# Will this change to a Trainium2 kernel pass its check?

The kernel runs 3 model parts in a row (unet, mamba780, pythia1b) on the 8 cores of one Trainium2 chip. It is written with Tile and Bass and kept as a source tree under src/, which a build step joins into one file. The check builds it, runs it in the instruction-level simulator with the race detector on, and compares the outputs with a reference. The source before the change passes.

## The change

~~~diff
--- a/src/schedule.py
+++ b/src/schedule.py
@@ -153,10 +153,8 @@
     k.sp.wait_ge(k.sem("mg.r24"), 64)
     stream.issue(k, pythia.L_PO, pythia.out(k) + pythia.down(k, 0) + pythia.down(k, 1))
     m_output.sum24(k, b[6])
-    rows.partial_send(k, 0)
     rows.partial_pe(k, 5, b[1], (k.sem("mg.t"), 3))
     rows.copy(k, 5, b[1])
-    rows.partial_send(k, 1)
     p_norm.mean(k, b[6][:, 312:336])
     rows.partial_pe(k, 6, b[2], (k.sem("mg.t"), 4))
     rows.copy(k, 6, b[2])
@@ -172,13 +170,15 @@
         p_qkv.project(k, i, out)
     rows.copy(k, 7, b[7])
     rows.copy(k, 8, b[5])
-    rows.partial_send(k, 2)
-    on_rank0_wait(k, "un.rows", GAIN, "y0.ok")
     k.pe.wait_ge(*rows.copied(k, 3))
     p_qkv.finish(k, b[4][:, 0:96], b[6][:, 0:48], b[0])
     k.pe.wait_ge(*rows.copied(k, 5))
     p_attention.scores(k, b[3], b[1])
     p_attention.softmax(k, b[1])
+    k.pool.wait_ge(*stream.loaded(k, pythia.L_DN1))
+    for j in range(3):
+        rows.partial_send(k, j)
+    on_rank0_wait(k, "un.rows", GAIN, "y0.ok")
     rows.squares_scale(k)
     ffn.up(k, b[0], range(0, 4))
     k.pe.wait_ge(k.sem("pq.dv"), 3)
@@ -187,15 +187,14 @@
     ffn.up(k, b[0], range(4, 8))
     load_table(k, GELU)
     ffn.gelu(k, b[0])
-    for j, bank in ((0, b[2]), (1, b[7])):
-        rows.finish(k, j, bank, rows.copied(k, 8))
-        rows.send(k, y1[j], j)
     p_output.partial(k, b[1])
+    k.pool.wait_ge(k.sem("mr.r2"), 16)
     p_output.send(k, b[1])
 def last_rows(k, y1):
     b = k.ps
-    rows.finish(k, 2, b[5])
-    rows.send(k, y1[2], 2)
+    for j, bank in ((0, b[2]), (1, b[7]), (2, b[5])):
+        rows.finish(k, j, bank, rows.copied(k, 8))
+        rows.send(k, y1[j], j)
     rows.stored(k, 0)
     rows.stored(k, 1)
     p_output.rows(k, b[0])
~~~

## Review

The change moves three partial_send calls, the rank 0 wait and rows.finish and rows.send in src/schedule.py. This read asks what stands around those calls in lines 100 to 179.

~~~text
$ cat -n src/schedule.py | sed -n '100,179p'
100	    for x in (2, 3, 4):
101	        m_conv.taps(k, x)
102	    ssd.link(k, b[7])
103	    for x in (2, 3, 4):
104	        m_conv.activate(k, x)
105	    proj.gate(k, b[6], 1, "mg.z", 1)
106	    gate.copy_z(k, 1, b[6])
107	    ssd.turn(k)
108	    ssd.values(k)
109	    k.pe.wait_ge(k.sem("mf.ac"), 16)
110	    proj.gate(k, b[6], 0, "mg.z", 2)
111	    gate.copy_z(k, 0, b[6])
112	    gate.silu(k, 2)
113	    k.pe.wait_ge(k.sem("mf.ac"), 18)
114	    ssd.states(k, b[7], b[0])
115	    for c in (1, 0):
116	        gate.silu(k, c)
117	    ssd.inside(k, 2, b[4])
118	    rows.spread(k, 0, b[1])
119	    rows.spread(k, 1, b[2])
120	    ssd.carried(k, 2, b[7])
121	    gate.gate(k, 2, b[4])
122	    ssd.inside(k, 1, b[5])
123	    ssd.carried_pe(k, 1, b[0])
124	    ssd.inside(k, 0, b[3])
125	    rows.spread(k, 2, b[1], (k.sem("mr.rx"), 1))
126	    gate.turn(k, 2, b[6])
127	    ssd.carried_dve(k, 1, b[0])
128	    m_output.partial24(k, b[7])
129	    k.pe.wait_ge(k.sem("mg.t"), 2)
130	    k.pe.wait_ge(k.sem("ms.dv"), 13)
131	    m_output.residual_rows(k, b[4], b[6])
132	    gate.gate(k, 1, b[5])
133	    rows.partial_pe(k, 0, b[7], (k.sem("mo.p24"), 1))
134	    rows.partial_pe(k, 1, b[5], (k.sem("mg.dv"), 2))
135	    p_prep.gains(k)
136	    rows.copy(k, 0, b[7])
137	    rows.copy(k, 1, b[5])
138	    m_output.residual_turn(k, b[0])
139	    gate.turn(k, 1, b[1])
140	    gate.gate(k, 0, b[3])
141	    rows.partial_pe(k, 2, b[4], (k.sem("mo.x"), 3))
142	    gate.turn(k, 0, b[2])
143	    rows.copy(k, 2, b[4])
144	    rows.squares_send(k)
145	    rows.partial_pe(k, 3, b[0], (k.sem("mo.x"), 4))
146	    rows.copy(k, 3, b[0])
147	    load_table(k, SQRT)
148	    rows.partial_pe(k, 4, b[3], (k.sem("mg.out"), 3))
149	    rows.copy(k, 4, b[3])
150	def pythia_layer(k, y1):
151	    b = k.ps
152	    k.sp.wait_ge(k.sem("mo.xp"), 1)
153	    k.sp.wait_ge(k.sem("mg.r24"), 64)
154	    stream.issue(k, pythia.L_PO, pythia.out(k) + pythia.down(k, 0) + pythia.down(k, 1))
155	    m_output.sum24(k, b[6])
156	    rows.partial_send(k, 0)
157	    rows.partial_pe(k, 5, b[1], (k.sem("mg.t"), 3))
158	    rows.copy(k, 5, b[1])
159	    rows.partial_send(k, 1)
160	    p_norm.mean(k, b[6][:, 312:336])
161	    rows.partial_pe(k, 6, b[2], (k.sem("mg.t"), 4))
162	    rows.copy(k, 6, b[2])
163	    p_norm.variance(k, b[6][:, 336:360])
164	    load_table(k, EXP)
165	    rows.partial_pe(k, 7, b[7], rows.copied(k, 0))
166	    rows.partial_pe(k, 8, b[5], rows.copied(k, 1))
167	    p_norm.affine(k, 0, "ha")
168	    p_norm.affine(k, 1, "hm")
169	    p_output.begin(k)
170	    k.pe.wait_ge(*rows.copied(k, 2))
171	    for i, out in enumerate((b[4][:, 0:48], b[4][:, 48:96], b[6][:, 0:48])):
172	        p_qkv.project(k, i, out)
173	    rows.copy(k, 7, b[7])
174	    rows.copy(k, 8, b[5])
175	    rows.partial_send(k, 2)
176	    on_rank0_wait(k, "un.rows", GAIN, "y0.ok")
177	    k.pe.wait_ge(*rows.copied(k, 3))
178	    p_qkv.finish(k, b[4][:, 0:96], b[6][:, 0:48], b[0])
179	    k.pe.wait_ge(*rows.copied(k, 5))
~~~

Lines 155 to 176 show the three partial_send calls interleaved with rows.copy 5 to 8 before the move. This read asks what follows them and in what order last_rows runs after pythia_layer.

~~~text
$ cat -n src/schedule.py | sed -n '180,259p'
180	    p_attention.scores(k, b[3], b[1])
181	    p_attention.softmax(k, b[1])
182	    rows.squares_scale(k)
183	    ffn.up(k, b[0], range(0, 4))
184	    k.pe.wait_ge(k.sem("pq.dv"), 3)
185	    p_attention.turn(k, b[3], b[4])
186	    p_attention.mix(k, b[6])
187	    ffn.up(k, b[0], range(4, 8))
188	    load_table(k, GELU)
189	    ffn.gelu(k, b[0])
190	    for j, bank in ((0, b[2]), (1, b[7])):
191	        rows.finish(k, j, bank, rows.copied(k, 8))
192	        rows.send(k, y1[j], j)
193	    p_output.partial(k, b[1])
194	    p_output.send(k, b[1])
195	def last_rows(k, y1):
196	    b = k.ps
197	    rows.finish(k, 2, b[5])
198	    rows.send(k, y1[2], 2)
199	    rows.stored(k, 0)
200	    rows.stored(k, 1)
201	    p_output.rows(k, b[0])
202	    rows.stored(k, 2)
203	    k.pool.wait_ge(k.sem("po.own"), 64)
204	    on_rank0_wait(k, "po.y", GAIN, "y2.ok")
205	    for n in (3, 4):
206	        k.pool.wait_ge(*sent(k, n))
207	    k.pool.wait_ge(k.sem("mg.l"), 16 * 12)
208	    k.pool.wait_ge(k.sem("mr.l"), 16 * 3)
209	    sends_done(k, 5)
210	def store(k, out, dram):
211	    with k.tc.If(k.rank(k.sp) == 0):
212	        k.nc.sync.dma_start(out=out, in_=dram)
213	def run(k):
214	    arena.place(k, unet.PLAN)
215	    arena.place(k, mamba.PLAN)
216	    arena.place(k, pythia.PLAN)
217	    arena.banks(k)
218	    y0 = k.nc.dram_tensor("y0_rows", [512, 1280], BF)
219	    y1 = [k.nc.dram_tensor(f"y1_rows{j}", [128, 1536], BF) for j in range(3)]
220	    with arena.section(k, "unet"):
221	        unet_layer(k)
222	    with arena.section(k, "mamba", [("y0.ok", [y0]), *((f"y1.{j}", [y1[j]]) for j in range(3)), ("y2.ok", [])]):
223	        mamba_stream(k, y0)
224	        mamba_layer(k, y0)
225	        pythia_layer(k, y1)
226	        last_rows(k, y1)
227	        p_output.biases(k)
228	        k.sp.wait_ge(*stream.loaded(k, pythia.L_DN1))
229	    with k.tc.manual_schedule(engines={mybir.EngineType.SP}):
230	        for half in (slice(0, 640), slice(640, 1280)):
231	            store(k, k.outs[0][:, half], y0[:, half])
232	        for j, i in enumerate(rows.BLOCKS):
233	            store(k, k.outs[1][128 * i : 128 * i + 128], y1[j][:, :])
234	        store(k, k.outs[2], k.sb["y2row"][:])
~~~

The surroundings of the moved calls are in schedule.py. This search asks in which file the functions partial_send, finish, send, copied and on_rank0_wait are defined.

~~~text
$ grep -rnE 'def (partial_send|finish|send|copied|on_rank0_wait|squares_scale|stored|squares_send|issue|loaded|partial_pe|rows)\b|rows\.py|import|include' src
src/main.py:1:from src import schedule
src/main.py:2:from src.common.kernel import Kernel
src/main.py:3:from src.mamba.config import SHARD as MAMBA_SHARD
src/main.py:4:from src.pythia.config import SHARD as PYTHIA_SHARD
src/main.py:5:from src.unet.config import SHARD as UNET_SHARD
src/mamba/proj.py:1:from src.common.project import pieces, whole
src/mamba/proj.py:2:from src.mamba.config import BC, MINE, U
src/mamba/proj.py:3:from src.mamba.norm import GATHER
src/mamba/norm.py:1:from src.common.exchange import arrival
src/mamba/norm.py:2:from src.common.kernel import ACT, ALU
src/mamba/norm.py:3:from src.common.roots import by_pool
src/mamba/norm.py:4:from src.mamba.config import CH, CHUNKS, EPS
src/mamba/output.py:1:from src.common.exchange import to_all
src/mamba/output.py:2:from src.common.kernel import ALU, AXIS, BF
src/mamba/output.py:3:from src.common.roots import by_act
src/mamba/output.py:4:from src.common.stream import loaded
src/mamba/output.py:5:from src.common.turn import columns, turn
src/mamba/output.py:6:from src.mamba.config import EPS, INNER, LAST
src/mamba/output.py:7:from src.mamba.plan import L_O
src/mamba/decay.py:1:from src.common.kernel import ACT, ALU
src/mamba/rows.py:1:from src.common.exchange import GAIN, deal, on_rank0_wait, to_rank0
src/mamba/rows.py:2:from src.common.kernel import ALU, AXIS
src/mamba/rows.py:3:from src.common.roots import by_pool
src/mamba/rows.py:4:from src.mamba.config import CH, EPS, INNER, ROWS
src/mamba/rows.py:25:def squares_send(k):
src/mamba/rows.py:29:def squares_scale(k):
src/mamba/rows.py:37:def copied(k, x):
src/mamba/rows.py:39:def partial_pe(k, x, bank, *waits):
src/mamba/rows.py:52:def partial_send(k, j):
src/mamba/rows.py:58:def finish(k, j, bank, *waits):
src/mamba/rows.py:68:def send(k, dram, j):
src/mamba/rows.py:77:def stored(k, j):
src/mamba/gate.py:1:from src.common.kernel import ACT, ALU, BF
src/mamba/gate.py:2:from src.common.turn import columns, turn as turn_blocks
src/mamba/gate.py:3:from src.mamba.config import MINE
src/mamba/plan.py:1:from concourse import bass
src/mamba/plan.py:2:from src.common.arena import pack
src/mamba/plan.py:3:from src.common.kernel import BF, F32, P
src/mamba/plan.py:4:from src.mamba.config import BC, CH, CHUNKS, EXTRA, HEADS, LAST, MINE, ROWS, U, WIDTH
src/mamba/plan.py:5:from src.unet.plan import LOADS as UNET_LOADS
(148 lines in all)
~~~

The definitions of partial_send, finish, send and stored stand in src/mamba/rows.py, and last_rows follows pythia_layer in run. This read asks which engines, tiles and semaphores those functions use.

~~~text
$ cat -n src/mamba/rows.py | sed -n '1,80p'
1	from src.common.exchange import GAIN, deal, on_rank0_wait, to_rank0
2	from src.common.kernel import ALU, AXIS
3	from src.common.roots import by_pool
4	from src.mamba.config import CH, EPS, INNER, ROWS
5	BLOCKS = (2, 1, 0)
6	WHO = "ddadaaaaa"
7	def residual(k):
8	    s, p = k.sb, k.pool
9	    p.wait_ge(k.sem("un.y"), 4)
10	    deal(k, s["rx"][:, :, 0:1280], s["xt"][:, 0:3], "R (S a) i c -> S a i (R c)", k.sem("mr.x"), k.sem("mg.l"))
11	def repeat(k):
12	    k.pool.wait_ge(k.sem("mr.x"), 16)
13	    k.pool.tensor_copy(k.sb["rx"][:, :, 1280:CH], k.sb["rx"][:, :, 0:256]).then_inc(k.sem("mr.dup"), 1)
14	def spread(k, j, bank, *waits):
15	    s, i = k.sb, BLOCKS[j]
16	    for wait in ((k.sem("mr.dup"), 1), *waits):
17	        k.pe.wait_ge(*wait)
18	    for n in range(3):
19	        mm = k.pe.matmul(bank[32 * n : 32 * n + 32, :], s["eye_bf"][0:ROWS, 0:32], s["rx"][:, i, 512 * n : 512 * n + 512], tile_position=(0, 32 * n))
20	    mm.then_inc(k.sem("mr.sp"), 1)
21	    k.act.wait_ge(k.sem("mr.sp"), j + 1)
22	    k.act.copy(s["rxs"][:, i], bank[0:96, :]).then_inc(k.sem("mr.rx"), 1)
23	def squares_begin(k):
24	    k.pool.memset(k.sb["ssr"][:], 1.0)
25	def squares_send(k):
26	    k.pool.wait_ge(k.sem("mg.sq"), 3)
27	    for n in range(3):
28	        deal(k, k.sb["ssr"][32 * n : 32 * n + ROWS], k.sb["ssq"][:], "R (S a) i -> S a R i", k.sem("mr.s"), k.sem("mg.l"))
29	def squares_scale(k):
30	    v, dv, rs = k.dve, k.sem("mr.dv"), k.sb["rs"][:]
31	    v.wait_ge(k.sem("mr.s"), 48)
32	    v.tensor_reduce(rs, k.sb["ssr"][:].rearrange("p r i -> p i r"), AXIS.X, ALU.add).then_inc(dv, 1)
33	    v.wait_ge(dv, 1)
34	    v.tensor_scalar(rs, rs, 1.0 / INNER, EPS, ALU.mult, ALU.add).then_inc(dv, 1)
35	    k.pool.wait_ge(dv, 2)
36	    by_pool(k, rs).then_inc(k.sem("mr.pool"), 1)
37	def copied(k, x):
38	    return k.sem(f"mr.e{WHO[x]}"), WHO[: x + 1].count(WHO[x])
39	def partial_pe(k, x, bank, *waits):
40	    s, pe, i, n = k.sb, k.pe, BLOCKS[x // 3], x % 3
41	    for wait in ((k.sem("mg.t"), 2 + x // 3), *waits):
42	        pe.wait_ge(*wait)
43	    for m in range(3):
44	        mm = pe.matmul(bank[:], s["gT"][:, m, 128 * i : 128 * i + 128], s["wor"][:, m, 512 * n : 512 * n + 512], start=(m == 0), stop=(m == 2))
45	    mm.then_inc(k.sem("mr.pe"), 1)
46	def copy(k, x, bank):
47	    j, n = x // 3, x % 3
48	    eng = {"a": k.act, "d": k.dve}[WHO[x]]
49	    dst = (k.sb["pb"][:, j] if j < 2 else k.sb["pb2"][:])[:, 512 * n : 512 * n + 512]
50	    eng.wait_ge(k.sem("mr.pe"), x + 1)
51	    (eng.copy if WHO[x] == "a" else eng.tensor_copy)(dst, bank[:]).then_inc(copied(k, x)[0], 1)
52	def partial_send(k, j):
53	    k.pool.wait_ge(k.sem("mg.r24"), 64)
54	    for x in range(3 * j, 3 * j + 3):
55	        k.pool.wait_ge(*copied(k, x))
56	    src = k.sb["pb"][:, j] if j < 2 else k.sb["pb2"][:]
57	    deal(k, k.sb["rb"][:, BLOCKS[j]], src, "R (S a) c -> S (R a) c", k.sem(f"mr.r{j}"), k.sem("mr.l"))
58	def finish(k, j, bank, *waits):
59	    s, pe, v, i = k.sb, k.pe, k.dve, BLOCKS[j]
60	    for wait in ((k.sem(f"mr.r{j}"), 16), *waits):
61	        pe.wait_ge(*wait)
62	    for n in range(3):
63	        mm = pe.matmul(bank[32 * n : 32 * n + 32, :], s["pick"][:, 0:32], s["rb"][:, i, 512 * n : 512 * n + 512], tile_position=(0, 32 * n))
64	    mm.then_inc(k.sem("mr.fin"), 1)
65	    for wait in ((k.sem("mr.fin"), j + 1), (k.sem("mr.pool"), 1), (k.sem("mr.rx"), 3)):
66	        v.wait_ge(*wait)
67	    v.scalar_tensor_tensor(s["yb"][0:96, i], bank[0:96, :], s["rs"][:, i : i + 1], s["rxs"][:, i], ALU.mult, ALU.add).then_inc(k.sem("mr.y"), 1)
68	def send(k, dram, j):
69	    out = dram.rearrange("(s a) c -> s a c", s=8)
70	    def moves(r):
71	        return [(out[r, :, 512 * n : 512 * n + 512], k.sb["yb"][32 * n : 32 * n + ROWS, BLOCKS[j]]) for n in range(3)]
72	    k.pool.wait_ge(k.sem("mr.y"), j + 1)
73	    k.act.wait_ge(k.sem("mr.y"), j + 1)
74	    for dst, src in moves(0):
75	        k.act.dma_start(out=dst, in_=src).then_inc(k.sem(f"mo.own{j}"), 16)
76	    to_rank0(k, moves, f"mo.rows{j}")
77	def stored(k, j):
78	    k.pool.wait_ge(k.sem(f"mo.own{j}"), 48)
79	    on_rank0_wait(k, f"mo.rows{j}", GAIN, f"y1.{j}")
~~~

The imports of rows.py name src/common/exchange.py as home of deal, to_rank0 and on_rank0_wait. This read asks how they send, what they wait for and which semaphores they step.

~~~text
$ cat -n src/common/exchange.py | sed -n '1,80p'
1	from concourse.bass import Dst, RemoteDMATransfer
2	from concourse.replica_groups import get_cc_xor_peer_info
3	from src.common.kernel import CORES
4	PIECES = 64
5	def to_all(k, dst, src, pattern, arrived, local, **sizes):
6	    return k.pool.remote_dma_broadcast_einops(dst, src, remote_sem=arrived, local_sem=local, repeat=pattern, sizes=sizes or None)
7	def deal(k, dst, src, pattern, arrived, local):
8	    return k.pool.remote_dma_broadcast_einops(dst, src, remote_sem=arrived, local_sem=local, rearrange=pattern)
9	def arrival(k, n, piece):
10	    return k.sem(f"ag{n % 2}{piece}")
11	def sent(k, n):
12	    return k.sem(f"agl{n % 2}"), PIECES * (n // 2 + 1)
13	def gather160(k, n, buf, wide, fold, cut, sem, value):
14	    width = wide.shape[1]
15	    js = width // 128
16	    local = k.sem(f"agl{n % 2}")
17	    def straight(piece, a, b):
18	        to_all(k, buf[:, 0:8, a:b], wide[:, a:b], "R p t -> S p R t", arrival(k, n, piece), local)
19	    k.pool.wait_ge(sem, value - 1)
20	    straight("A", 0, cut)
21	    k.pool.wait_ge(sem, value)
22	    for h in range(2):
23	        to_all(k, buf[:, 8 + h, 0:width], fold[h : 32 * js : 2, :], "R (j c) t -> S (R c) (j t)", arrival(k, n, "F"), local, j=js)
24	    straight("B", cut, width)
25	def engines(rank):
26	    mask = get_cc_xor_peer_info(rank, rank).peer_dma_mask
27	    return [e for e in range(16) if mask >> e & 1]
28	GAIN = sum(len(engines(r)) for r in range(1, CORES))
29	def to_rank0(k, moves, sem):
30	    for arm in k.pool.switch_core_id(n=128):
31	        r = arm.logical % CORES
32	        if r == 0:
33	            k.pool.nop()
34	            continue
35	        peer = get_cc_xor_peer_info(arm.logical, r)
36	        assert peer.peer_dma_mask == sum(1 << e for e in engines(r))
37	        pieces = [([src], [Dst(dst, rid=peer.peer_routing_id, pnc=peer.peer_pid, write_sem=k.sem(sem))]) for dst, src in moves(r)]
38	        k.pool.remote_dma_fused([RemoteDMATransfer(dma_engine_mask=peer.peer_dma_mask, pieces=pieces)], local_sem=k.sem("p2p"))
39	def on_rank0_wait(k, sem, value, ready):
40	    for arm in k.pool.switch_core_id(n=128):
41	        if arm.logical % CORES == 0:
42	            k.pool.wait_ge(k.sem(sem), value)
43	        else:
44	            k.pool.nop()
45	    k.pool.nop().then_inc(k.sem(ready), 1)
46	def sends_done(k, calls):
47	    for arm in k.pool.switch_core_id(n=128):
48	        r = arm.logical % CORES
49	        if r:
50	            k.pool.wait_ge(k.sem("p2p"), calls * len(engines(r)))
51	        else:
52	            k.pool.nop()
~~~

Here rows.py lines 52 to 75 show that partial_send deals pb or pb2 into rb on Pool, that finish reads rb and that send reads yb. Hazards: pb, pb2 or rb shared with live tiles, banks 2, 7 and 5, the count on the L_DN1 semaphore, Pool order. This search asks where these tiles are placed.

~~~text
$ grep -rnE '"(pb|pb2|rb|yb|rs|rxs|pick|ssr)"|L_DN1|L_DN0|L_PO' src
src/mamba/output.py:50:            mm = pe.matmul(bank[:, LAST * ch : LAST * ch + LAST], s["r24"][:, h, 128 * ch : 128 * ch + 128], s["pick"][0:96, 32 + 24 * h : 56 + 24 * h],
src/mamba/rows.py:22:    k.act.copy(s["rxs"][:, i], bank[0:96, :]).then_inc(k.sem("mr.rx"), 1)
src/mamba/rows.py:24:    k.pool.memset(k.sb["ssr"][:], 1.0)
src/mamba/rows.py:28:        deal(k, k.sb["ssr"][32 * n : 32 * n + ROWS], k.sb["ssq"][:], "R (S a) i -> S a R i", k.sem("mr.s"), k.sem("mg.l"))
src/mamba/rows.py:30:    v, dv, rs = k.dve, k.sem("mr.dv"), k.sb["rs"][:]
src/mamba/rows.py:32:    v.tensor_reduce(rs, k.sb["ssr"][:].rearrange("p r i -> p i r"), AXIS.X, ALU.add).then_inc(dv, 1)
src/mamba/rows.py:49:    dst = (k.sb["pb"][:, j] if j < 2 else k.sb["pb2"][:])[:, 512 * n : 512 * n + 512]
src/mamba/rows.py:56:    src = k.sb["pb"][:, j] if j < 2 else k.sb["pb2"][:]
src/mamba/rows.py:57:    deal(k, k.sb["rb"][:, BLOCKS[j]], src, "R (S a) c -> S (R a) c", k.sem(f"mr.r{j}"), k.sem("mr.l"))
src/mamba/rows.py:63:        mm = pe.matmul(bank[32 * n : 32 * n + 32, :], s["pick"][:, 0:32], s["rb"][:, i, 512 * n : 512 * n + 512], tile_position=(0, 32 * n))
src/mamba/rows.py:67:    v.scalar_tensor_tensor(s["yb"][0:96, i], bank[0:96, :], s["rs"][:, i : i + 1], s["rxs"][:, i], ALU.mult, ALU.add).then_inc(k.sem("mr.y"), 1)
src/mamba/rows.py:71:        return [(out[r, :, 512 * n : 512 * n + 512], k.sb["yb"][32 * n : 32 * n + ROWS, BLOCKS[j]]) for n in range(3)]
src/mamba/plan.py:11:PLAN += pack("UG", 0, [("rx", (ROWS, 3, CH), BF), ("r24", (96, 2, CH), BF), ("link", (P, 384), BF), ("put2", (P, 2, 128), BF), ("pb", (P, 2, CH), BF),
src/mamba/plan.py:12:                       ("ssg24", (LAST, 8), F32), ("ssr", (96, 8, 3), F32)])
src/mamba/plan.py:13:PLAN += pack("UG", 9216, [("yb", (P, 3, 512), BF)])
src/mamba/plan.py:15:PLAN += pack("MA", 7680, [("rb", (P, 3, CH), BF)])
src/mamba/plan.py:19:PLAN += pack("UA", 19456, [("wcol", (P, 10), BF), ("pick", (P, 112), BF)])
src/mamba/plan.py:29:    ("rs", (96, 3), F32), ("rs24", (24, 1), F32), ("pickx", (P, 112), F32)])
src/mamba/plan.py:30:PLAN += pack("UG", 12288, [("pb2", (P, CH), BF)])
src/mamba/plan.py:31:PLAN += pack("MA", 16992, [("rxs", (96, 3, 512), BF)])
src/mamba/prep.py:47:    v.tensor_copy(s["pick"][:], s["pickx"][:]).then_inc(dv, 1)
src/pythia/output.py:5:from src.pythia.plan import L_DN0, L_DN1, L_PO
src/pythia/output.py:18:    for wait in ((k.sem("po.dv"), 2), (k.sem("pn.ac"), 1), loaded(k, L_PO), (k.sem("pa.dv"), 11)):
src/pythia/output.py:26:    for wait in (loaded(k, L_DN0), loaded(k, L_DN1), (k.sem("pf.ac"), 1)):
src/pythia/output.py:43:    for lhs, rhs in ((s["pick"][0:TOK, 80:112], lambda g: s["rv"][:, g]), (s["ones_bf"][0:2, 0:32], lambda g: s["pbias"][:, 512 * g : 512 * g + 512])):
src/pythia/plan.py:20:L_VP, L_UP0, L_UP1, L_PO, L_DN0, L_DN1 = range(MAMBA_LOADS, MAMBA_LOADS + 6)
src/schedule.py:154:    stream.issue(k, pythia.L_PO, pythia.out(k) + pythia.down(k, 0) + pythia.down(k, 1))
src/schedule.py:228:        k.sp.wait_ge(*stream.loaded(k, pythia.L_DN1))
~~~

The switch_core_id arms and the deal helper are in exchange.py lines 7 to 52, with no wait inside deal. This read asks how src/mamba/plan.py places the tiles of the row exchange.

~~~text
$ cat -n src/mamba/plan.py | sed -n '1,80p'
1	from concourse import bass
2	from src.common.arena import pack
3	from src.common.kernel import BF, F32, P
4	from src.mamba.config import BC, CH, CHUNKS, EXTRA, HEADS, LAST, MINE, ROWS, U, WIDTH
5	from src.unet.plan import LOADS as UNET_LOADS
6	KC = CHUNKS + EXTRA
7	PLAN = pack("CONST", 4096, [("tri", (P, 128), F32), ("ones_f", (P, 128), F32), ("mask4", (P, 512), BF), ("mask_f", (P, 512), F32)])
8	PLAN += pack("MW", 0, [("wub", (P, KC, WIDTH), BF), ("wz", (P, KC, MINE), BF), ("wdt", (P, KC, HEADS), BF)])
9	PLAN += pack("CONST", 1632, [("tri_bf", (P, 128), BF), ("dah", (P, 18), BF), ("dal", (P, 18), BF), ("gT24", (P, 3, 32), BF)])
10	PLAN += pack("MO", 0, [("wor", (P, 3, CH), BF)])
11	PLAN += pack("UG", 0, [("rx", (ROWS, 3, CH), BF), ("r24", (96, 2, CH), BF), ("link", (P, 384), BF), ("put2", (P, 2, 128), BF), ("pb", (P, 2, CH), BF),
12	                       ("ssg24", (LAST, 8), F32), ("ssr", (96, 8, 3), F32)])
13	PLAN += pack("UG", 9216, [("yb", (P, 3, 512), BF)])
14	PLAN += pack("UG", 15360, [("p24", (96, 512), BF)])
15	PLAN += pack("MA", 7680, [("rb", (P, 3, CH), BF)])
16	PLAN += pack("UA", 6400, [
17	    ("E", (P, 18, 128), BF), ("vald", (P, 3, MINE), BF), ("vald2", (P, 2, MINE), BF), ("S1", (P, MINE), BF), ("S2", (P, MINE), BF),
18	    ("ysum", (P, 2, MINE), F32)])
19	PLAN += pack("UA", 19456, [("wcol", (P, 10), BF), ("pick", (P, 112), BF)])
20	PLAN += pack("UA", 2560, [("xrow", (LAST, CH), BF), ("xres", (P, 12, LAST), BF)])
21	PLAN += pack("MA", 0, [("sq", (P, CHUNKS, 384), BF)])
22	PLAN += pack("MA", 0, [("sz", (P, 3, MINE), BF), ("mg", (P, 3, MINE), BF), ("gT", (P, 3, 384), BF), ("sqj", (P, MINE), BF)])
23	PLAN += pack("MA", 7680, [("Rb", (P, 384), F32), ("uS", (P, 5, 392), BF), ("valT", (P, 3, 384), BF), ("putT", (P, 384), BF), ("getT", (P, 384), BF)])
24	PLAN += pack("MA", 16992, [
25	    ("dg", (P, 20, 128), BF), ("dskip", (P, 3, 128), BF), ("mvrow", (17, 128), BF), ("trow", (4, 640), BF), ("brow3", (1, 18), BF),
26	    ("gcol", (P, 17), F32), ("tapc", (P, 20), F32), ("b18", (P, 18), F32), ("skc", (P, 3), F32), ("rst", (P, 3), F32),
27	    ("dx", (P, 18), F32), ("dl", (P, 18), F32), ("dt", (P, 18), F32), ("da", (P, 18), F32), ("na", (P, 6), F32), ("nrl", (P, 18), F32),
28	    ("tot", (P, 18), F32), ("er", (P, 18), F32), ("de", (P, 18), F32), ("et", (P, 18), F32), ("ssq", (P, 3), F32),
29	    ("rs", (96, 3), F32), ("rs24", (24, 1), F32), ("pickx", (P, 112), F32)])
30	PLAN += pack("UG", 12288, [("pb2", (P, CH), BF)])
31	PLAN += pack("MA", 16992, [("rxs", (96, 3, 512), BF)])
32	FIRST = UNET_LOADS
33	L_U, L_UX, L_BC, L_BCX, L_KP, L_Z, L_ZX, L_O = range(FIRST, FIRST + 8)
34	LOADS = FIRST + 8
35	def _rows(dst, src):
36	    by = src.rearrange("(r q) n -> r q n", q=160)
37	    return [(dst[:, 0:8], src.rearrange("(r q) n -> q r n", q=160)[0:128])] + [(dst[:, 8 + h], by[:, 128 + h : 160 : 2]) for h in range(2)]
38	def _extra(dst, src):
39	    last = src[1408:1440].rearrange("(c h) n -> c h n", h=2)
40	    return [(dst[:, 10], src[1280:1408]), (dst[0:96, 11], src[1440:1536]), (dst[0:16, 12:14], last)]
41	def loads(k):
42	    wub, w = k.sb["wub"], {x: k.ins[f"mamba780_w_{x}"] for x in "zu"}
43	    mine = w["u"][:, bass.ds(k.rank(k.sp) * MINE, MINE)]
44	    out = []
45	    for dst, src in ((wub[:, :, U:BC], mine), (wub[:, :, BC:WIDTH], w["u"][:, 3072:3328]), (k.sb["wz"], w["z"])):
46	        out += [_rows(dst, src[0:1280]), _extra(dst, src)]
47	    return out[:4], out[4:]
48	def dt_loads(k):
49	    dst, src = k.sb["wdt"], k.ins["mamba780_w_dt"]
50	    return _rows(dst, src[0:1280]) + _extra(dst, src)
51	def output_loads(k):
52	    by = k.ins["mamba780_w_o"].rearrange("(m p) n -> p m n", p=128)
53	    return [[(k.sb["wor"][:, m], by[:, m]) for m in range(3)]]
54	def vectors(k):
55	    s, ins = k.sb, {x: k.ins[f"mamba780_{x}"] for x in ("g_a", "taps", "dt_bias", "a_log", "skip", "g_o")}
56	    g, r = ins["g_a"], s["mvrow"]
57	    by = g[0:1280].rearrange("(r q) -> r q", q=160)
58	    out = [(r[0:8, :], by[:, 0:128], False)]
59	    out += [(r[8 + h : 9 + h, :].rearrange("o (r c) -> o r c", r=8), by[:, 128 + h : 160 : 2].unsqueeze(0), True) for h in range(2)]
60	    out += [(r[10:11, :], g[1280:1408].unsqueeze(0), False), (r[11:12, 0:96], g[1440:1536].unsqueeze(0), False)]
61	    out += [(r[12 + h : 13 + h, 0:16], g[1408 + h : 1440 : 2].unsqueeze(0), True) for h in range(2)]
62	    out += [(r[14:17, :], ins["g_o"].rearrange("(m p) -> m p", p=128), False)]
63	    mine = ins["taps"][:, bass.ds(k.rank(k.act) * MINE, MINE)]
64	    out += [(s["trow"][:, 0:384], mine, False), (s["trow"][:, 384:640], ins["taps"][:, 3072:3328], False)]
65	    return out + [(s["brow3"][:, 6 * i : 6 * i + 6], ins[x].unsqueeze(0), False) for i, x in enumerate(("dt_bias", "a_log", "skip"))]
~~~

In run, pythia_layer follows mamba_layer, and the search for L_DN1 shows a src/pythia/plan.py. This read asks which Pythia tiles and loads lie at which offsets.

~~~text
$ cat -n src/pythia/plan.py | sed -n '1,80p'
1	from src.common.arena import pack
2	from src.common.kernel import BF, F32, P
3	from src.mamba.plan import L_KP, LOADS as MAMBA_LOADS
4	from src.pythia.config import CHUNKS, HEAD, NROWS, OWN, TOK, UP
5	PLAN = pack("PK", 0, [("kT", (P, 2, TOK, 128), BF), ("pwq", (P, CHUNKS, HEAD), BF), ("pwk", (P, CHUNKS, HEAD), BF), ("pwv", (P, CHUNKS, HEAD), BF),
6	                      ("vp", (P, TOK, HEAD), BF)])
7	PLAN += pack("MA", 0, [("kp", (P, TOK, HEAD), BF)])
8	PLAN += pack("UW", 0, [("wup", (P, CHUNKS, 128 * UP), BF)])
9	PLAN += pack("UW", 0, [("pbias", (2, 2048), BF)])
10	PLAN += [("wdown", (P, UP, 2048), BF, "MW", 0), ("pwo", (P, 2, 2048), BF, "MW", 32768)]
11	PLAN += pack("SPARE", 3584, [("prow", (NROWS, 128), BF), ("pcol", (P, NROWS), F32), ("rot", (64, 64), BF)])
12	PLAN += pack("UA", 1280, [("y2row", (TOK, 2048), BF)])
13	PLAN += pack("UA", 6400, [
14	    ("xT", (P, CHUNKS, TOK), BF), ("ha", (P, CHUNKS, TOK), BF), ("hm", (P, CHUNKS, TOK), BF), ("pgain", (P, 4, CHUNKS, TOK), BF), ("pt1", (P, CHUNKS, TOK), BF),
15	    ("xf", (P, OWN, TOK), F32), ("xsq", (P, OWN, TOK), BF), ("xh", (P, OWN, TOK), BF), ("rsb", (P, TOK), F32), ("lnm", (P, TOK), F32), ("lnr", (P, TOK), F32),
16	    ("dgs", (TOK, TOK), F32), ("qk", (P, 2, 2, TOK), BF), ("vT", (P, 2, TOK), F32), ("prod", (P, 2, TOK), F32), ("sS", (P, TOK), F32),
17	    ("pe1", (TOK, 130), BF), ("pT", (P, TOK), BF), ("dg2", (TOK, 2, TOK), F32), ("rp", (P, 2, TOK), F32), ("mixT", (P, 2, 32), BF),
18	    ("upb", (P, UP, TOK), F32), ("hid", (P, UP, TOK), BF), ("eye8", (P, 128), BF)])
19	PLAN += pack("MA", 0, [("rv", (TOK, 4, 512), BF), ("po", (P, 512), BF), ("y2s", (P, 512), BF), ("smx", (TOK, 4), F32)])
20	L_VP, L_UP0, L_UP1, L_PO, L_DN0, L_DN1 = range(MAMBA_LOADS, MAMBA_LOADS + 6)
21	def _thirds(dst, src, cuts):
22	    return [(dst[:, a:b], src[:, a:b]) for a, b in zip(cuts, cuts[1:])]
23	def _rows(x):
24	    return x.rearrange("(k p) n -> p k n", p=128)
25	def early(k):
26	    past = k.ins["pythia1b_k_past"].rearrange("b o s e -> s (b o) e")
27	    return [_thirds(k.sb["kp"], past, (0, 8, 16, 24))]
28	def attention(k, x, a, b):
29	    return [(k.sb[f"pw{x}"][:, a:b], _rows(k.ins[f"pythia1b_w_{x}"])[:, a:b])]
30	def values(k):
31	    return [_thirds(k.sb["vp"], k.ins["pythia1b_v_past"].rearrange("b o s e -> s (b o) e"), (0, 8, 16, 24))]
32	def up(k, half):
33	    cuts = (0, 3, 6, 8) if half == 0 else (8, 11, 14, 16)
34	    return [_thirds(k.sb["wup"], _rows(k.ins["pythia1b_w_up"]), cuts)]
35	def down(k, half):
36	    cuts = (0, 2, 3, 4) if half == 0 else (4, 6, 7, 8)
37	    return [_thirds(k.sb["wdown"], _rows(k.ins["pythia1b_w_down"]), cuts)]
38	def out(k):
39	    o, w = _rows(k.ins["pythia1b_w_o"]), k.sb["pwo"]
40	    return [[(w[:, 0], o[:, 0]), (w[:, 1, 0:1024], o[:, 1, 0:1024]), (w[:, 1, 1024:2048], o[:, 1, 1024:2048])]]
~~~

The plans place rb at MA 7680, rv, po, y2s and smx from MA 0 over mamba tiles, yb at UG 9216 and pb2 at UG 12288. Hazards include rv arriving over live tiles and po over gT. This read asks what p_output.partial, send and rows wait for.

~~~text
$ cat -n src/pythia/output.py | sed -n '1,80p'
1	from src.common.exchange import deal, to_rank0
2	from src.common.kernel import ALU
3	from src.common.stream import issue_by, loaded
4	from src.pythia.config import TOK, UP
5	from src.pythia.plan import L_DN0, L_DN1, L_PO
6	GROUPS = range(4)
7	def begin(k):
8	    k.dve.tensor_scalar(k.sb["eye8"][:], k.sb["eye"][:], 0.125, None, ALU.mult).then_inc(k.sem("po.dv"), 1)
9	    k.dve.memset(k.sb["mixT"][:, :, TOK:32], 0.0).then_inc(k.sem("po.dv"), 1)
10	def biases(k):
11	    k.sp.wait_ge(k.sem("pf.pe"), 1)
12	    issue_by(k.sp, k.sem("w.b"), [(k.sb["pbias"][i : i + 1, :], k.ins[f"pythia1b_{x}"].unsqueeze(0)) for i, x in enumerate(("b_o", "b_down"))])
13	def partial(k, bank):
14	    s, pe = k.sb, k.pe
15	    def add(g, lhs, rhs, a, b, start=False, stop=False):
16	        n = lhs.shape[1]
17	        return pe.matmul(bank[32 * g : 32 * g + n, a:b], lhs, rhs, start=start, stop=stop, skip_group_check=True, tile_position=(0, 32 * g))
18	    for wait in ((k.sem("po.dv"), 2), (k.sem("pn.ac"), 1), loaded(k, L_PO), (k.sem("pa.dv"), 11)):
19	        pe.wait_ge(*wait)
20	    for m in range(2):
21	        for g in GROUPS:
22	            add(g, s["mixT"][:, m], s["pwo"][:, m, 512 * g : 512 * g + 512], 0, 512, start=(m == 0))
23	    for i in range(4):
24	        for g in GROUPS:
25	            add(g, s["xT"][:, 4 * g + i], s["eye8"][:], 128 * i, 128 * i + 128)
26	    for wait in (loaded(k, L_DN0), loaded(k, L_DN1), (k.sem("pf.ac"), 1)):
27	        pe.wait_ge(*wait)
28	    for j in range(UP):
29	        for g in GROUPS:
30	            mm = add(g, s["hid"][:, j], s["wdown"][:, j, 512 * g : 512 * g + 512], 0, 512, stop=(j == UP - 1))
31	    mm.then_inc(k.sem("po.pe"), 1)
32	def send(k, bank):
33	    s, v, p, dv = k.sb, k.dve, k.pool, k.sem("po.dv")
34	    v.wait_ge(k.sem("po.pe"), 1)
35	    v.tensor_copy(s["po"][:], bank[:]).then_inc(dv, 1)
36	    p.wait_ge(dv, 3)
37	    for g in GROUPS:
38	        deal(k, s["rv"][:, g], s["po"][32 * g : 32 * g + TOK, :], "R (S a) c -> S (R a) c", k.sem("po.r"), k.sem("mg.l"))
39	def rows(k, bank):
40	    s, pe, v, n = k.sb, k.pe, k.dve, TOK // 8
41	    pe.wait_ge(k.sem("po.r"), 64)
42	    pe.wait_ge(k.sem("w.b"), 32)
43	    for lhs, rhs in ((s["pick"][0:TOK, 80:112], lambda g: s["rv"][:, g]), (s["ones_bf"][0:2, 0:32], lambda g: s["pbias"][:, 512 * g : 512 * g + 512])):
44	        for g in GROUPS:
45	            mm = pe.matmul(bank[32 * g : 32 * g + 32, :], lhs, rhs(g), start=(lhs.shape[0] == TOK), stop=(lhs.shape[0] == 2), skip_group_check=True,
46	                           tile_position=(0, 32 * g))
47	    mm.then_inc(k.sem("po.pe"), 1)
48	    v.wait_ge(k.sem("po.pe"), 2)
49	    v.tensor_copy(s["y2s"][:], bank[:]).then_inc(k.sem("po.dv"), 1)
50	    def moves(r):
51	        return [(s["y2row"][n * r : n * r + n, 512 * g : 512 * g + 512], s["y2s"][32 * g : 32 * g + n, :]) for g in GROUPS]
52	    for eng in (k.pool, k.act):
53	        eng.wait_ge(k.sem("po.dv"), 4)
54	    issue_by(k.act, k.sem("po.own"), moves(0))
55	    to_rank0(k, moves, "po.y")
~~~

Line 228 of schedule.py uses stream.loaded for L_DN1 on SP, and the change adds that wait on Pool. This read asks how src/common/stream.py counts loads and what an issue waits for.

~~~text
$ cat -n src/common/stream.py | sed -n '1,80p'
1	RING = 8
2	TURN = 48
3	def ring(k, i):
4	    return k.sem(f"w{i % RING}")
5	def loaded(k, i):
6	    return ring(k, i), TURN * (i // RING + 1)
7	def issue(k, first, loads):
8	    for i, parts in enumerate(loads, first):
9	        assert len(parts) == 3
10	        if i >= RING:
11	            k.sp.wait_ge(ring(k, i), TURN * (i // RING))
12	        for dst, src in parts:
13	            k.sp.dma_start(out=dst, in_=src).then_inc(ring(k, i), 16)
14	def issue_by(eng, sem, parts):
15	    for dst, src in parts:
16	        eng.dma_start(out=dst, in_=src).then_inc(sem, 16)
~~~

stream.py counts ring i%8 in turns of 48, so the loads L_PO to L_DN1 are counted in rings of 8 by index. This search asks for the LOADS totals and constants that fix the ring of L_DN1.

~~~text
$ grep -rnE 'LOADS|^(L_|FIRST|TOK|HEAD|UP|CH|MINE|ROWS|CHUNKS|OWN|LAST|PAST|EXTRA|INNER)|range\(' src/unet/plan.py
57:L_C1, L_C2, L_Q, L_K, L_QS, L_KS = 0, 2, 5, 6, 7, 8
58:LOADS = 9
60:    by = src.rearrange("(r q) n -> r q n", q=160)
61:    return [(dst[:, 0:8], src.rearrange("(r q) n -> q r n", q=160)[0:128])] + [(dst[:, 8 + h], by[:, 128 + h : 160 : 2]) for h in range(2)]
72:    by = src.rearrange("(k q) n -> q k n", q=320)
73:    last = src.rearrange("(k q) n -> k q n", q=320)[:, 128:192].rearrange("k (x h) n -> k x (h n)", h=2)
74:    return [(wo[:, 0:8:2], by[0:128]), (wo[:, 1:8:2], by[192:320]), (wo[:, 8:10].rearrange("p h n -> p (h n)"), last)]
~~~

L_DN1 is index 22, on w6 at count 144, behind index 14. This read asks how gate.turn and the writes of gT in src/mamba/gate.py are ordered.

~~~text
$ cat -n src/mamba/gate.py | sed -n '1,60p'
1	from src.common.kernel import ACT, ALU, BF
2	from src.common.turn import columns, turn as turn_blocks
3	from src.mamba.config import MINE
4	def copy_z(k, c, bank):
5	    k.act.wait_ge(k.sem("mj.pe"), 11 - c)
6	    k.act.wait_ge(k.sem("mn.pool"), 1)
7	    k.act.activation(k.sb["sz"][:, c], bank[:, 0:MINE], ACT.Identity, scale=k.sb["rst"][:, c : c + 1]).then_inc(k.sem("mg.z"), 1)
8	def silu(k, c):
9	    k.act.wait_ge(k.sem("mg.z"), 3 - c)
10	    k.act.activation(k.sb["sz"][:, c], k.sb["sz"][:, c], ACT.Silu).then_inc(k.sem("mg.ac"), 1)
11	def gate(k, c, bank):
12	    s, v, a = k.sb, k.dve, k.act
13	    v.wait_ge(k.sem("ms.pe"), 10 - 2 * c)
14	    v.wait_ge(k.sem("mg.ac"), 3 - c)
15	    y = bank[:, 0:MINE]
16	    if c:
17	        v.wait_ge(k.sem("ms.dv"), 14 - c)
18	        v.tensor_tensor(s["ysum"][:, c - 1], y, s["ysum"][:, c - 1], ALU.add).then_inc(k.sem("mg.dv"), 1)
19	        v.wait_ge(k.sem("mg.dv"), 3 - c)
20	        y = s["ysum"][:, c - 1]
21	    v.tensor_tensor(s["mg"][:, c], y, s["sz"][:, c], ALU.mult).then_inc(k.sem("mg.out"), 1)
22	    a.wait_ge(k.sem("mg.out"), 3 - c)
23	    if c < 2:
24	        a.wait_ge(k.sem("mg.sq"), 2 - c)
25	    a.activation(s["sqj"][:], s["mg"][:, c], ACT.Square, accum_out=s["ssq"][:, c : c + 1]).then_inc(k.sem("mg.sq"), 1)
26	def turn(k, c, bank):
27	    s, pe, v, n = k.sb, k.pe, k.dve, 3 - c
28	    b = bank[:].bitcast(BF)
29	    pe.wait_ge(k.sem("mg.out"), n)
30	    turn_blocks(k, zip(columns(b, 3), columns(s["mg"][:, c], 3))).then_inc(k.sem("mg.pe"), 1)
31	    v.wait_ge(k.sem("mg.pe"), n)
32	    src = b[:, 0:384].rearrange("p (m t) -> p m t", m=3)
33	    gain = s["gcol"][:, 14:17].unsqueeze(2)
34	    if c == 2:
35	        v.tensor_tensor(s["gT24"][:, :, 0:24], src[:, :, 104:128], gain.to_broadcast([128, 3, 24]), ALU.mult).then_inc(k.sem("mg.t"), 1)
36	    v.tensor_tensor(s["gT"][:, :, 128 * c : 128 * c + 128], src, gain.to_broadcast([128, 3, 128]), ALU.mult).then_inc(k.sem("mg.t"), 1)
~~~

gate.py line 25 and 30 show the last mg readers, ACT and PE. Does the changed kernel pass the check?

## Verdict

1. The change delays the three partial_send and the un.rows wait until Pool sees L_DN1, moves finish and send 0 and 1 to last_rows, and adds Pool's mr.r2 wait.
2. L_DN1: index 17+5=22, ring w6, count 48*3=144, behind index 14; the total is 144, so the wait is exact. SP issues it after mo.xp and mg.r24 (schedule.py 152-154).
3. rv (MA 0-4096) lands over peers' sz and mg. Formerly finish 0 and 1 on PE waited mr.r0 and mr.r1 before p_output.partial. Now mr.r2 at 16 means that each peer passed copied(6..8), behind mr.pe 9, PE's mg turns and ACT's squares. This is the weightiest risk; closed.
4. po (4096-5120) overlaps gT (4608-6912); DVE writes it after po.pe, behind partial_pe 8 on PE. Closed.
5. pb, pb2 and rb live longer: UG holds no Pythia tile, rb starts at 7680, and smx ends near 6176. yb ends at 12288, where pb2 starts. Closed.
6. Banks 2, 7, 5: finish waits copied(8); copies 4 to 8 are all ACT, and attention, ffn and output use banks 0, 1, 3, 4, 6.
7. mr.pool, mr.y, p2p and mg.l keep their counts. Deadlock closed: no partial_send waits for a moved step.

Forecast: passes.

## The check

~~~text
tile_stack_unet_mamba780_pythia1b.py: 39 modules, 1890 lines
Relative error of output 0 in the simulator: 2.766e-03
Relative error of output 1 in the simulator: 4.697e-03
Relative error of output 2 in the simulator: 5.557e-03
1 passed
~~~

## What the pass rests on

The check passed. The Pool wait on mr.r2 replaces the PE waits on mr.r0 and mr.r1 ahead of p_output.send. This search asks whether documentation describes race detection.

~~~text
$ grep -rnE 'race detect|RaceCondition|happens-before|vector clock' docs
(library or docs, not printed)
~~~

This run asks whether Pool's wait on mr.r2 is what orders the arrival of rv after the peers' reads of mg.

Pool's wait on mr.r2 ahead of p_output.send shows that every peer has passed partial_send 2, hence copied(8) and the PE work up to partial_pe 8. Without it the latest arrivals known to a sender are mg.r24 and mr.s. The peers send mr.s after mg.sq 3, which covers ACT's squares of mg but not PE's gate.turn for c=0 (schedule.py line 142), which reads mg at MA 2304 to 3072. The remote write into rv, MA 0 to 4096, then has no order with that read.

~~~diff
--- a/src/schedule.py
+++ b/src/schedule.py
@@ -188,7 +188,6 @@
     load_table(k, GELU)
     ffn.gelu(k, b[0])
     p_output.partial(k, b[1])
-    k.pool.wait_ge(k.sem("mr.r2"), 16)
     p_output.send(k, b[1])
 def last_rows(k, y1):
     b = k.ps
~~~

Data race: the race detector likely reports a RaceCondition between a peer's remote write into rv and a read or write of mg or sz on the receiving core, with no change in values.

~~~text
tile_stack_unet_mamba780_pythia1b.py: 39 modules, 1889 lines
E   concourse.bass_interp.WorkerRaceCondition: Worker process crashed during simulation: 2 (exit code 1), 3 (exit code 1), 5 (exit code 1), 6 (exit code 1), 8 (exit code 1)
E   Worker 2 raised bass_rust.RaceCondition: Multi-core race on timed_kernel/rv_251: prior op issued by core 1, current op issued by core 4 (detected on core 1)
E   WRITE(timed_kernel/rv_251) without proper synchronization with prior op READ(timed_kernel/mg_179) which is core 1 PE instruction #1154, but this WRITE is only synchronized with core 1 PE instructions through #1149.
E   Prior Instruction I-2563 :  PE Matmult out=[dt.bfloat16@bank2_set+128:[[1024, 128], [1, 128]]] in=[dt.bfloat16@timed_kernel/eye_bf_97_set:[[128, 128], [1, 128]], dt.bfloat16@timed_kernel/mg_179_set+128:[[1152, 128], [1, 128]]] start_tensor_calc=True stop_tensor_calc=True is_transpose=True tile_size=(128, 128) tile_position=(0, 0)  layer=timed_kernel
E   Current Instruction I-3478 :  PL RemoteDMABroadcastHostgenTriggerAnt out=[dt.bfloat16@timed_kernel/rv_251_set+1024:[[2048, 24], [1, 512]]] in=[dt.bfloat16@timed_kernel/po_252_set+32768:[[512, 24], [1, 512]]] contiguous_bytes=1024 remote_sem=228 remote_sem_name=po_r local_sem_update=SyncUpdate(sync_type='semaphore', id=179, ant_name='mg_l', update_mode='sem-add-imm', update_value=16, update_reg=None) src_stride_d=786432 src_stride_i=262144 src_stride_j=0 dst_stride_s=786432 dst_stride_i=262144 dst_stride_j=0 dim_i=3 dim_j=1 dst_shared=False cce=0 cce_dtype=0 replica_group_size=8 port_peer_only=False  layer=timed_kernel
E   Prior READ AP: PhysicalAccessPattern(ap=[[1152, 128], [1, 128]], offset=128, dtype=dt.bfloat16, dynamic_ap_info=None, memref='timed_kernel/mg_179', memsetref='timed_kernel/mg_179_set', shape_register=None, bass_ap=None)
E   Current WRITE AP: PhysicalAccessPattern(ap=[[2048, 3], [1, 512]], offset=25600, dtype=dt.bfloat16, dynamic_ap_info=None, memref='timed_kernel/rv_251', memsetref='timed_kernel/rv_251_set', shape_register=None, bass_ap=None)
E   Shadow view of prior READ:1104
E   Shadow view of current WRITE:2667
E   Prior Instruction Traceback:
E     File "test_sim_stack_unet_mamba780_pythia1b.py", line 1161, in test_tile_stack_unet_mamba780_pythia1b
E       _rtest()
E     File "test_sim_stack_unet_mamba780_pythia1b.py", line 867, in test_tile_stack_unet_mamba780_pythia1b
E       _ret = tile_stack_unet_mamba780_pythia1b_kernel(tc, ins, outs)
E     File "src/main.py:9, in tile_stack_unet_mamba780_pythia1b_kernel
E       schedule__run(common_kernel__Kernel(tc, ins, outs))
E     File "src/schedule.py:222, in schedule__run
E       schedule__mamba_layer(k, y0)
E     File "src/schedule.py:142, in schedule__mamba_layer
E       mamba_gate__turn(k, 0, b[2])
E     File "src/mamba/gate.py:30, in mamba_gate__turn
E       common_turn__turn(k, zip(common_turn__columns(b, 3), common_turn__columns(s["mg"][:, c], 3))).then_inc(k.sem("mg.pe"), 1)
E     File "src/common/turn.py:5, in common_turn__turn
E       instruction = k.pe.transpose(dst, src, eye[0:n, 0:n])
E   Current Instruction Traceback:
E     File "test_sim_stack_unet_mamba780_pythia1b.py", line 1161, in test_tile_stack_unet_mamba780_pythia1b
E       _rtest()
E     File "test_sim_stack_unet_mamba780_pythia1b.py", line 867, in test_tile_stack_unet_mamba780_pythia1b
E       _ret = tile_stack_unet_mamba780_pythia1b_kernel(tc, ins, outs)
E     File "src/main.py:9, in tile_stack_unet_mamba780_pythia1b_kernel
E       schedule__run(common_kernel__Kernel(tc, ins, outs))
E     File "src/schedule.py:223, in schedule__run
E       schedule__pythia_layer(k, y1)
E     File "src/schedule.py:191, in schedule__pythia_layer
E       pythia_output__send(k, b[1])
E     File "src/pythia/output.py:38, in pythia_output__send
E       common_exchange__deal(k, s["rv"][:, g], s["po"][32 * g : 32 * g + pythia_config__TOK, :], "R (S a) c -> S (R a) c", k.sem("po.r"), k.sem("mg.l"))
E     File "src/common/exchange.py:8, in common_exchange__deal
E       return k.pool.remote_dma_broadcast_einops(dst, src, remote_sem=arrived, local_sem=local, rearrange=pattern)
E     File "concourse/bass.py", line 830, in remote_dma_broadcast_einops
E   (The other workers' errors are in this exception's `raised`, and on stderr.)
1 failed
~~~

## Why

By src/mamba/plan.py and src/pythia/plan.py, rv (MA 0 to 4096) overlaps mg (from MA 2304), which PE reads in gate.turn. Each core's partial_send 2 waits for copied(6) to copied(8), which follow PE work after the last turn. Pool's wait for mr.r2 at 16 before p_output.send therefore orders the remote write after the peers' reads. Removing only that wait gave a RaceCondition: core 4's write to rv against core 1's PE read of mg, from schedule.py line 142. The runs do not isolate the L_DN1 wait.

Here the remote write to rv held where an arrival sent after each peer's last turn of mg was awaited first (mr.r1 before the change, mr.r2 after), and raced with neither awaited.

Read before the verdict: src/schedule.py:100-179, src/schedule.py:180-259, src/mamba/rows.py:1-80, src/common/exchange.py:1-80, src/mamba/plan.py:1-80, src/pythia/plan.py:1-80, src/pythia/output.py:1-80, src/common/stream.py:1-80, src/mamba/gate.py:1-60.
